# Will this change to a Trainium2 kernel pass its check?

The kernel runs 3 model parts in a row (vith, stable3, phimoe) on the 8 cores of one Trainium2 chip. It is written with Tile and Bass and kept as a source tree under src/, which a build step joins into one file. The check builds it, runs it in the instruction-level simulator with the race detector on, and compares the outputs with a reference. The source before the change passes.

## The change

~~~diff
--- a/src/common/sems.py
+++ b/src/common/sems.py
@@ -11,7 +11,7 @@
     "hn",
     "gate",
     "xo",
-    "r_mix", "r_h20", "r_h21", "r_h22",
+    "r_mix", "r_h20", "r_h20b", "r_h21", "r_h22",
     "r_in0", "r_in1", "r_in2", "r_in3", "r_m",
     "r_n1", "r_n2", "r_h", "r_b", "r_res",
     "r_y00", "r_y01", "r_y02", "r_y10", "r_y11", "r_y20", "r_y21",
--- a/src/schedule.py
+++ b/src/schedule.py
@@ -7,7 +7,7 @@
 from src.vith import order as vith
 def settle(k):
     s, pool = k.s, k.pool
-    vith_sends = (s.t_mix, 2), (s.t_h2, 3), (s.t_n, 2), (s.t_p0, 2), (s.t_p1, 2), (s.t_p2, 2)
+    vith_sends = (s.t_mix, 2), (s.t_h2, 4), (s.t_n, 2), (s.t_p0, 2), (s.t_p1, 2), (s.t_p2, 2)
     other_sends = (s.t_q0, 4), (s.t_q1, 4), (s.t_h, 1), (s.t_m, 1), (s.t_y, 9), (s.t_cr, 3), (s.hello, 1)
     for sem, n in vith_sends + other_sends:
         pool.wait_ge(sem, SENT * n)
--- a/src/vith/mlp.py
+++ b/src/vith/mlp.py
@@ -8,22 +8,23 @@
     return (k.t.hid0, k.t.hid1)[g % 2]
 def part(k, m):
     return ((k.t.part0[:], k.s.t_p0), (k.t.part1[:], k.s.t_p1), (k.t.part2[:], k.s.t_p2))[m % 3]
-def up(k, g, u, f, a, d):
+def up(k, g, u, f, a, d, i=None):
     s, T, pe = k.s, k.t, k.pe
-    ps = k.pa[a % 2][:, 0, :256]
+    cols = slice(0, 256) if g else slice(i * 128, i * 128 + 128)
+    ps = k.pa[a % 2][:, 0, cols]
     if f == 0:
         if g:
             pe.wait_ge((s.r_h21, s.r_h22)[g - 1], GAIN)
         pe.wait_ge(s.ld[N["w_up"] % 16], 16 * (N["w_up"] // 16 + 1))
     pe.wait_ge(s.a_free, max(a - 1, 0))
     for j in range(KT):
-        if g == f == 0 and j in (0, 4, 8):
-            pe.wait_ge((s.a_free, s.d_free)[j > 0], (a, d - 1, d)[j // 4])
-        tokens = T.all2[:, u, :, j].rearrange("p r i q -> p i r q") if g else first_group(k)[:, j]
+        if g == f == 0 and j in (0, 4):
+            pe.wait_ge(*((s.d_free, d) if j else (s.a_free, a)))
+        tokens = T.all2[:, u, :, j].rearrange("p r i q -> p i r q") if g else first_group(k)[:, j, cols]
         op = pe.matmul(ps, T.w_up[:, j, f::HID], tokens, start=j == 0, stop=j == KT - 1)
     op.then_inc(s.a_full, 1)
     k.act.wait_ge(s.a_full, a + 1)
-    k.act.activation(hidden(k, g)[:, f, :], ps, FN.Gelu_apprx_tanh, bias=col(k, "b_up", f)).then_inc(s.a_free, 1)
+    k.act.activation(hidden(k, g)[:, f, cols], ps, FN.Gelu_apprx_tanh, bias=col(k, "b_up", f)).then_inc(s.a_free, 1)
     return a + 1
 def down(k, g, i, a, d, after_a, between=None):
     s, T, pe = k.s, k.t, k.pe
--- a/src/vith/norm2.py
+++ b/src/vith/norm2.py
@@ -38,9 +38,10 @@
             op.then_inc((s.a_free, s.d_free)[j == 9], 1)
     return a + 1, d + 1
 def send_first(k, n):
-    u = GROUPS[0]
-    k.pool.wait_ge(k.s.n_xn, n + 1)
-    push(k, k.t.h2r[:], k.t.h2[32 * u : 32 * u + 32, :], k.s.r_h20, k.s.t_h2, repeat="R (i p) n -> S (R p) i n", sizes={"i": 2})
+    s, lo = k.s, 32 * GROUPS[0]
+    k.pool.wait_ge(s.n_xn, n + 1)
+    for i, recv in enumerate((s.r_h20, s.r_h20b)):
+        push(k, k.t.h2r[:, i], k.t.h2[lo + 16 * i : lo + 16 * i + 16, :], recv, s.t_h2, repeat="R p n -> S (R p) n")
 def send(k, after_a, after_d):
     s, T = k.s, k.t
     k.pool.wait_ge(s.a_free, after_a)
@@ -49,28 +50,25 @@
         push(k, T.all2[:, u], T.h2T[:, u], recv, s.t_h2, repeat="R p j i q -> S p R j i q")
 def first_group(k):
     return k.t.all2[:, GROUPS[0]].rearrange("p r j i q -> p (r j i q)").rearrange("p (j n) -> p j n", j=10)
-def first_columns(k, a, d):
+def first_columns(k, i, a, d):
     s, T, pe = k.s, k.t, k.pe
-    pe.wait_ge(s.r_h20, GAIN)
-    out = first_group(k)
+    pe.wait_ge((s.r_h20, s.r_h20b)[i], GAIN)
+    out = first_group(k)[:, :, i * 128 : i * 128 + 128]
     for js, eng, free, full, n, slot in (
         (range(4), k.act, s.a_free, s.a_full, a, k.pa[a % 2]),
-        (range(4, 8), k.dve, s.d_free, s.d_full, d, k.pd[d % 2]),
-        (range(8, 10), k.dve, s.d_free, s.d_full, d + 1, k.pd[(d + 1) % 2]),
+        (range(4, 10), k.dve, s.d_free, s.d_full, d, k.pd[d % 2]),
     ):
+        place = [slot[:, x // 4, x % 4 * 128 : x % 4 * 128 + 128] for x in range(6)]
         pe.wait_ge(free, max(n - 1, 0))
-        for x, j in enumerate(js):
-            for i in range(2):
-                lo = x % 2 * 256 + i * 128
-                op = pe.matmul(slot[:, x // 2, lo : lo + 128], T.h2r[:, i, j::10], T.eye[:], start=True, stop=True)
+        for ps, j in zip(place, js):
+            op = pe.matmul(ps, T.h2r[:, i, j::10], T.eye[:], start=True, stop=True)
         op.then_inc(full, 1)
         eng.wait_ge(full, n + 1)
-        for x, j in enumerate(js):
-            ps = slot[:, x // 2, x % 2 * 256 : x % 2 * 256 + 256]
+        for ps, j in zip(place, js):
             if eng is k.act:
                 op = eng.activation(out[:, j], ps, FN.Identity, scale=col(k, "g_m", j), bias=col(k, "b_m", j))
             else:
                 op = eng.tensor_scalar(out[:, j], ps, col(k, "g_m", j), col(k, "b_m", j), OP.mult, OP.add)
         op.then_inc(free, 1)
-    return a + 1, d + 2
+    return a + 1, d + 1
 
--- a/src/vith/order.py
+++ b/src/vith/order.py
@@ -142,9 +142,7 @@
     some = k.t.raw3[:, 0, 0].rearrange("p j c -> p (j c)")[:, :512]
     warm.keep_d(k, d, some, 12)
     warm.table(k, FN.Gelu_apprx_tanh)
-    for j in range(4, 6):
-        weights.combine(k, j)
-    a, d = norm2.first_columns(k, a, d)
+    a, d = norm2.first_columns(k, 0, a, d)
     k.pe.wait_ge(k.s.a_free, a - 1)
     for _ in range(3):
         k.pe.matmul(k.pa[a % 2][:, 0, :], k.t.eye[:], some, start=True, stop=True)
@@ -154,13 +152,18 @@
     finish.give_credit(k, g, d)
     return d
 def mlp_groups(k, a, d, y0):
-    for f in range(HID):
-        a = mlp.up(k, 0, GROUPS[0], f, a, d)
-    weights.combine(k, 6)
+    held = []
+    for i in range(2):
+        if i:
+            a, d = norm2.first_columns(k, 1, a, d)
+        for f in range(HID):
+            a = mlp.up(k, 0, GROUPS[0], f, a, d, i)
+            if (i, f) in ((0, 2), (1, 1), (1, 3)):
+                weights.combine(k, 4 + i + f // 3)
+        held.append(a)
     phimoe_load.middle(k, a)
-    held = a
     for i in range(2):
-        a, d = mlp.down(k, 0, i, a, d, held)
+        a, d = mlp.down(k, 0, i, a, d, held[i])
         mlp.send(k, 0, i, a, d)
     for f in range(HID):
         a = mlp.up(k, 1, GROUPS[1], f, a, d)
~~~

## Review

The change splits the first group's h2 exchange into two halves with a new semaphore r_h20b, and reorders the first-group up steps. This read asks how src/vith/norm2.py stands before the change: who fills h2, who waits for n_xn, and how slots a and d are counted.

~~~text
$ cat -n src/vith/norm2.py | sed -n '1,80p'
1	from src.common import norm
2	from src.common.consts import col
3	from src.common.exchange import GAIN, push
4	from src.common.flip import blocks, flip
5	from src.common.stream import N
6	from src.common.types import FN, OP
7	from src.vith.config import GROUPS
8	ROWS = slice(0, 96)
9	def part(k, n, cols, after_d):
10	    k.dve.wait_ge(k.s.d_free, after_d)
11	    return norm.part(k, n, k.t.x1[:], ROWS, 1280, range(cols.start // 320, cols.stop // 320))
12	def rows(k, n, last):
13	    norm.root(k, n, ROWS, last)
14	    norm.center(k, n, k.t.x1[:], ROWS, k.t.h2[:])
15	def add_bias(k, n):
16	    s, T, pool = k.s, k.t, k.pool
17	    pool.wait_ge(s.ld[N["b_down"] % 16], 16 * (N["b_down"] // 16 + 1))
18	    pool.wait_ge(s.n_xn, n + 1)
19	    pool.tensor_tensor(T.x1[:], T.x1[:], T.b_down[:], OP.add).then_inc(s.xo, 1)
20	def columns(k, n, a, d):
21	    s, T, pe = k.s, k.t, k.pe
22	    pe.wait_ge(s.n_xn, n + 1)
23	    halves = blocks(k.pa[a % 2], 4, 96), blocks(k.pd[d % 2], 6, 96)
24	    pe.wait_ge(s.a_free, max(a - 1, 0))
25	    flip(k, halves[0], T.h2[:], ROWS, range(4), 10).then_inc(s.a_full, 1)
26	    pe.wait_ge(s.d_free, max(d - 1, 0))
27	    flip(k, halves[1], T.h2[:], ROWS, range(4, 10), 10).then_inc(s.d_full, 1)
28	    k.act.wait_ge(s.colf, 2)
29	    k.act.wait_ge(s.a_full, a + 1)
30	    k.dve.wait_ge(s.d_full, d + 1)
31	    for j in range(10):
32	        ps = (halves[0][:, j] if j < 4 else halves[1][:, j - 4]).rearrange("p (u i q) -> p u i q", u=3, i=2)
33	        if j < 4:
34	            op = k.act.activation(T.h2T[:, :, j], ps, FN.Identity, scale=col(k, "g_m", j), bias=col(k, "b_m", j))
35	        else:
36	            op = k.dve.tensor_scalar(T.h2T[:, :, j], ps, col(k, "g_m", j), col(k, "b_m", j), OP.mult, OP.add)
37	        if j in (3, 9):
38	            op.then_inc((s.a_free, s.d_free)[j == 9], 1)
39	    return a + 1, d + 1
40	def send_first(k, n):
41	    u = GROUPS[0]
42	    k.pool.wait_ge(k.s.n_xn, n + 1)
43	    push(k, k.t.h2r[:], k.t.h2[32 * u : 32 * u + 32, :], k.s.r_h20, k.s.t_h2, repeat="R (i p) n -> S (R p) i n", sizes={"i": 2})
44	def send(k, after_a, after_d):
45	    s, T = k.s, k.t
46	    k.pool.wait_ge(s.a_free, after_a)
47	    k.pool.wait_ge(s.d_free, after_d)
48	    for u, recv in zip(GROUPS[1:], (s.r_h21, s.r_h22)):
49	        push(k, T.all2[:, u], T.h2T[:, u], recv, s.t_h2, repeat="R p j i q -> S p R j i q")
50	def first_group(k):
51	    return k.t.all2[:, GROUPS[0]].rearrange("p r j i q -> p (r j i q)").rearrange("p (j n) -> p j n", j=10)
52	def first_columns(k, a, d):
53	    s, T, pe = k.s, k.t, k.pe
54	    pe.wait_ge(s.r_h20, GAIN)
55	    out = first_group(k)
56	    for js, eng, free, full, n, slot in (
57	        (range(4), k.act, s.a_free, s.a_full, a, k.pa[a % 2]),
58	        (range(4, 8), k.dve, s.d_free, s.d_full, d, k.pd[d % 2]),
59	        (range(8, 10), k.dve, s.d_free, s.d_full, d + 1, k.pd[(d + 1) % 2]),
60	    ):
61	        pe.wait_ge(free, max(n - 1, 0))
62	        for x, j in enumerate(js):
63	            for i in range(2):
64	                lo = x % 2 * 256 + i * 128
65	                op = pe.matmul(slot[:, x // 2, lo : lo + 128], T.h2r[:, i, j::10], T.eye[:], start=True, stop=True)
66	        op.then_inc(full, 1)
67	        eng.wait_ge(full, n + 1)
68	        for x, j in enumerate(js):
69	            ps = slot[:, x // 2, x % 2 * 256 : x % 2 * 256 + 256]
70	            if eng is k.act:
71	                op = eng.activation(out[:, j], ps, FN.Identity, scale=col(k, "g_m", j), bias=col(k, "b_m", j))
72	            else:
73	                op = eng.tensor_scalar(out[:, j], ps, col(k, "g_m", j), col(k, "b_m", j), OP.mult, OP.add)
74	        op.then_inc(free, 1)
75	    return a + 1, d + 2
~~~

Printed: the old first_columns took two d slots and guarded free at n-1; its PSUM slots are taken from k.pa and k.pd, and its matmuls read T.h2r. This read asks how src/vith/order.py counts a and d around first_columns and mlp_groups, and where weights.combine calls sit.

~~~text
$ cat -n src/vith/order.py | sed -n '95,174p'
95	    a = value_rows(1, a)
96	    for n in range(4):
97	        if n < 3:
98	            d = attend.row_max(k, n + 1, 0, d, cols)
99	        if n < 2:
100	            a = held = value_rows((2, 5)[n], a)
101	        d = lifted = attend.lift_part(k, n, d, scored)
102	        if n < 3:
103	            d = attend.row_max(k, n + 1, 1, d, cols)
104	        else:
105	            warm.keep_d(k, d, k.t.qkT[:, 0, :512], 2)
106	        a = attend.weights(k, n, 0, a, lifted)
107	        if n:
108	            d = attend.values(k, n - 1, d, held)
109	            if n == 2:
110	                out_proj.send_mix(k, 0, d)
111	        else:
112	            a = value_rows(3, a)
113	        if n < 3:
114	            d = scored = attend.row_max(k, n + 1, 2, d, cols)
115	        for j in range(1, 3):
116	            a = attend.weights(k, n, j, a, lifted)
117	            if n == 0 and j == 1:
118	                a = value_rows(4, a)
119	        held = a
120	    warm.keep_d(k, d, k.t.qkT[:, 0, :512], 5)
121	    d = attend.values(k, 3, d, held)
122	    return a, d
123	def owner(k, a, d):
124	    out_proj.send_mix(k, 1, d)
125	    warm.keep_d(k, d, k.t.qkT[:, 0, :512], 8)
126	    weights.combine(k, 0)
127	    a, d = out_proj.flip_mix(k, a, d)
128	    warm.keep_d(k, d, k.t.qkT[:, 0, :512], 2)
129	    after = a, d
130	    for j in range(1, 4):
131	        weights.combine(k, j)
132	    for cols in (slice(0, 640), slice(640, 960), slice(960, 1280)):
133	        d = out_proj.project(k, cols, d, *after)
134	        last = norm2.part(k, 6, cols, d)
135	    phimoe_load.first(k, d)
136	    norm2.rows(k, 6, last)
137	    norm2.send_first(k, 6)
138	    a = weights.bias(k, a)
139	    a, d = norm2.columns(k, 6, a, d)
140	    norm2.send(k, a, d)
141	    norm2.add_bias(k, 6)
142	    some = k.t.raw3[:, 0, 0].rearrange("p j c -> p (j c)")[:, :512]
143	    warm.keep_d(k, d, some, 12)
144	    warm.table(k, FN.Gelu_apprx_tanh)
145	    for j in range(4, 6):
146	        weights.combine(k, j)
147	    a, d = norm2.first_columns(k, a, d)
148	    k.pe.wait_ge(k.s.a_free, a - 1)
149	    for _ in range(3):
150	        k.pe.matmul(k.pa[a % 2][:, 0, :], k.t.eye[:], some, start=True, stop=True)
151	    return a, d
152	def fold(k, g, d):
153	    d = finish.fold_group(k, g, d)
154	    finish.give_credit(k, g, d)
155	    return d
156	def mlp_groups(k, a, d, y0):
157	    for f in range(HID):
158	        a = mlp.up(k, 0, GROUPS[0], f, a, d)
159	    weights.combine(k, 6)
160	    phimoe_load.middle(k, a)
161	    held = a
162	    for i in range(2):
163	        a, d = mlp.down(k, 0, i, a, d, held)
164	        mlp.send(k, 0, i, a, d)
165	    for f in range(HID):
166	        a = mlp.up(k, 1, GROUPS[1], f, a, d)
167	        if f % 2 == 0:
168	            weights.combine(k, 7 + f // 2)
169	    held = a
170	    sends = []
171	    for i in range(2):
172	        a, d = mlp.down(k, 1, i, a, d, held, None if i else lambda d: fold(k, 0, d))
173	        if i == 0:
174	            finish.norm_group(k, 7, 0, d)
~~~

The old first_columns in src/vith/norm2.py lines 52 to 75 is known. This read asks what src/vith/mlp.py holds for up, down, send and their waits, since the change alters the columns and the d_free waits in up.

~~~text
$ cat -n src/vith/mlp.py | sed -n '1,80p'
1	from src.common.consts import col
2	from src.common.exchange import GAIN, SENT, scatter_tile
3	from src.common.stream import N
4	from src.common.types import FN
5	from src.vith.config import HID, KT
6	from src.vith.norm2 import first_group
7	def hidden(k, g):
8	    return (k.t.hid0, k.t.hid1)[g % 2]
9	def part(k, m):
10	    return ((k.t.part0[:], k.s.t_p0), (k.t.part1[:], k.s.t_p1), (k.t.part2[:], k.s.t_p2))[m % 3]
11	def up(k, g, u, f, a, d):
12	    s, T, pe = k.s, k.t, k.pe
13	    ps = k.pa[a % 2][:, 0, :256]
14	    if f == 0:
15	        if g:
16	            pe.wait_ge((s.r_h21, s.r_h22)[g - 1], GAIN)
17	        pe.wait_ge(s.ld[N["w_up"] % 16], 16 * (N["w_up"] // 16 + 1))
18	    pe.wait_ge(s.a_free, max(a - 1, 0))
19	    for j in range(KT):
20	        if g == f == 0 and j in (0, 4, 8):
21	            pe.wait_ge((s.a_free, s.d_free)[j > 0], (a, d - 1, d)[j // 4])
22	        tokens = T.all2[:, u, :, j].rearrange("p r i q -> p i r q") if g else first_group(k)[:, j]
23	        op = pe.matmul(ps, T.w_up[:, j, f::HID], tokens, start=j == 0, stop=j == KT - 1)
24	    op.then_inc(s.a_full, 1)
25	    k.act.wait_ge(s.a_full, a + 1)
26	    k.act.activation(hidden(k, g)[:, f, :], ps, FN.Gelu_apprx_tanh, bias=col(k, "b_up", f)).then_inc(s.a_free, 1)
27	    return a + 1
28	def down(k, g, i, a, d, after_a, between=None):
29	    s, T, pe = k.s, k.t, k.pe
30	    m = 2 * g + i
31	    room, sent = part(k, m)
32	    pe.wait_ge(s.ld[N["w_down"] % 16], 16 * (N["w_down"] // 16 + 1))
33	    for c in range(2):
34	        if c and between:
35	            d = between(d)
36	        eng, free, full, n, ring = ((k.act, s.a_free, s.a_full, a, k.pa), (k.dve, s.d_free, s.d_full, d, k.pd))[c]
37	        ps = ring[n % 2]
38	        pe.wait_ge(free, max(n - 1, 0))
39	        for h in range(2):
40	            lo = c * 640 + h * 320
41	            for f in range(HID):
42	                if c == h == 0:
43	                    pe.wait_ge(s.a_free, after_a - HID + 1 + f)
44	                op = pe.matmul(ps[:, h, :320], hidden(k, g)[:, f, i * 128 : i * 128 + 128], T.w_down[:, f, lo : lo + 320], start=f == 0, stop=f == HID - 1)
45	        op.then_inc(full, 1)
46	        eng.wait_ge(full, n + 1)
47	        if m >= 3:
48	            eng.wait_ge(sent, SENT * (m // 3))
49	        out = room[:, c * 640 : c * 640 + 640].rearrange("p (h n) -> p h n", h=2)
50	        (eng.copy if eng is k.act else eng.tensor_copy)(out, ps[:, :, :320]).then_inc(free, 1)
51	    return a + 1, d + 1
52	def send(k, g, i, after_a, after_d):
53	    s = k.s
54	    room, sent = part(k, 2 * g + i)
55	    if g == 2 and i == 0:
56	        k.pool.wait_ge(s.cr0, GAIN)
57	    k.pool.wait_ge(s.a_free, after_a)
58	    k.pool.wait_ge(s.d_free, after_d)
59	    scatter_tile(k, k.t.inbox[:, 1 - g % 2, i], room, (s.r_in0, s.r_in1)[g % 2], sent)
~~~

Read: the up, down and held counts, with down waiting for a_free at after_a - HID + 1 + f. Hazards: push counts, PSUM slot width, combine order, and the h2r and all2 bytes. The change doubles the first pushes to t_h2 and splits them over r_h20 and r_h20b. This read asks what src/common/exchange.py defines for push, GAIN, SENT, and any limit on repeat patterns.

~~~text
$ cat -n src/common/exchange.py | sed -n '1,80p'
1	from src.common.types import ALL
2	GAIN = 16
3	PAIR_GAIN = 32
4	SENT = 16
5	def hello(k):
6	    k.pool.remote_sem_update_broadcast(k.s.hello, k.s.t_cr, bir_kernel_barrier=ALL)
7	def push(k, dst, src, recv, sent, **pattern):
8	    k.pool.remote_dma_broadcast_einops(dst, src, recv, sent, **pattern)
9	def scatter_tile(k, inbox, part, recv, sent):
10	    push(k, inbox, part, recv, sent, rearrange="R (S p) n -> S (R p) n")
11	def credit(k, sem):
12	    k.pool.remote_sem_update_broadcast(sem, k.s.t_cr)
~~~

The change touches h2, h2r, all2, hid0 and t_h2, whose placement is not printed yet. This search asks where each of these names appears in src/, so that neighbours in memory and other writers or readers can be checked.

~~~text
$ grep -rnE 'h2r|\bh2\b|h2T|all2|hid0|t_h2|r_h2' src
src/schedule.py:10:    vith_sends = (s.t_mix, 2), (s.t_h2, 3), (s.t_n, 2), (s.t_p0, 2), (s.t_p1, 2), (s.t_p2, 2)
src/common/sections.py:4:        "qkT P w_o w_up w_down own b_o b_down xo got mix mT h2 h2T x1 all2 h2r hid0 hid1 part0 part1 part2 inbox y0 n1 nT row3 "
src/common/sems.py:14:    "r_mix", "r_h20", "r_h21", "r_h22",
src/common/sems.py:18:    "t_mix", "t_h2", "t_n", "t_h", "t_y", "t_cr",
src/vith/norm2.py:14:    norm.center(k, n, k.t.x1[:], ROWS, k.t.h2[:])
src/vith/norm2.py:25:    flip(k, halves[0], T.h2[:], ROWS, range(4), 10).then_inc(s.a_full, 1)
src/vith/norm2.py:27:    flip(k, halves[1], T.h2[:], ROWS, range(4, 10), 10).then_inc(s.d_full, 1)
src/vith/norm2.py:34:            op = k.act.activation(T.h2T[:, :, j], ps, FN.Identity, scale=col(k, "g_m", j), bias=col(k, "b_m", j))
src/vith/norm2.py:36:            op = k.dve.tensor_scalar(T.h2T[:, :, j], ps, col(k, "g_m", j), col(k, "b_m", j), OP.mult, OP.add)
src/vith/norm2.py:43:    push(k, k.t.h2r[:], k.t.h2[32 * u : 32 * u + 32, :], k.s.r_h20, k.s.t_h2, repeat="R (i p) n -> S (R p) i n", sizes={"i": 2})
src/vith/norm2.py:48:    for u, recv in zip(GROUPS[1:], (s.r_h21, s.r_h22)):
src/vith/norm2.py:49:        push(k, T.all2[:, u], T.h2T[:, u], recv, s.t_h2, repeat="R p j i q -> S p R j i q")
src/vith/norm2.py:51:    return k.t.all2[:, GROUPS[0]].rearrange("p r j i q -> p (r j i q)").rearrange("p (j n) -> p j n", j=10)
src/vith/norm2.py:54:    pe.wait_ge(s.r_h20, GAIN)
src/vith/norm2.py:65:                op = pe.matmul(slot[:, x // 2, lo : lo + 128], T.h2r[:, i, j::10], T.eye[:], start=True, stop=True)
src/vith/mlp.py:8:    return (k.t.hid0, k.t.hid1)[g % 2]
src/vith/mlp.py:16:            pe.wait_ge((s.r_h21, s.r_h22)[g - 1], GAIN)
src/vith/mlp.py:22:        tokens = T.all2[:, u, :, j].rearrange("p r i q -> p i r q") if g else first_group(k)[:, j]
src/vith/plan.py:25:    "h2": (174336, (96, 1280), BF, 2, 2),
src/vith/plan.py:26:    "h2T": (176896, (128, 3, 10, 2, 16), BF, 2, 4),
src/vith/plan.py:28:    "all2": (16384, (128, 3, 8, 10, 2, 16), BF, 2, 4),
src/vith/plan.py:29:    "h2r": (183936, (128, 2, 1280), BF, 2, 3),
src/vith/plan.py:30:    "hid0": (50944, (128, 5, 256), BF, 3, 4),
src/phimoe/load.py:22:            k.sp.wait_ge(k.s.r_h22, GAIN)
~~~

The change moves weights.combine for columns 4, 5 and 6, whose own waits are not printed yet. This search asks where combine is defined and called, and which names its loads or releases share with other files.

~~~text
$ grep -rnE 'combine|raw3|raw\b|s\.comb|w3|\bwc' src
src/stable3/plan.py:3:    "row3": (9856, (128, 2, 480), BF, 2, 7),
src/stable3/plan.py:8:    "raw3": (101376, (128, 3, 2, 10, 320), BF, 0, 3),
src/stable3/plan.py:9:    "w3": (31744, (128, 10, 3, 320), BF, 2, 7),
src/stable3/weights.py:4:def combine(k, j):
src/stable3/weights.py:14:    act.activation(tmp, T.raw3[:, :, 0, j, :], FN.Copy, scale=col(k, "g_s", j)).then_inc(s.cb_a, 1)
src/stable3/weights.py:16:    dve.scalar_tensor_tensor(T.w3[:, j], T.raw3[:, :, 1, j, :], col(k, "g_s", 10 + j), tmp, OP.mult, OP.add).then_inc(s.cb_d, 1)
src/stable3/weights.py:31:            op = pe.matmul(slot[rows, b, :480], T.bcol[:, n, :], T.raw3[:, :, n // 10, n % 10, b * 160 : b * 160 + 160], start=n < 4, stop=n >= 16)
src/stable3/weights.py:34:    act.copy(T.row3[:], slot[:, :, :480]).then_inc(s.a_free, 1)
src/stable3/load.py:14:            load(k, f"{n}{h}", t.raw3[:, i, h], I[f"stable3_w_{n}"][h * 1280 : h * 1280 + 1280, :].rearrange("(p j) n -> p j n", p=128))
src/stable3/qkv.py:36:            pe.matmul(slot[:, u, :320], tokens, T.w3[:, j, x], start=j == 0, stop=False)
src/stable3/qkv.py:40:        op = pe.matmul(slot[:, u, :320], T.rows4[:], T.row3[:, :, x * 160 : x * 160 + 160], start=False, stop=True)
src/common/sections.py:3:        "eye low lowT one_row sel cols colf eps st mv rcp upper one_all zero b_qkv row_qkv bcol_a hT xn w_raw w_qkv xs qk v "
src/common/sections.py:4:        "qkT P w_o w_up w_down own b_o b_down xo got mix mT h2 h2T x1 all2 h2r hid0 hid1 part0 part1 part2 inbox y0 n1 nT row3 "
src/common/sections.py:5:        "bcol rows4 angles raw3 w3 tmp3 alln hn w_o3 gates gates_f chosen chosen_b count route pick pick_g back gates_all "
src/common/sections.py:9:        "eye low lowT sel eps st mv rcp x1 inbox y0 n1 nT row3 rows4 w3 alln hn w_o3 back cs sn P3a0 P3a1 P3b0 P3b1 part3 "
src/common/sections.py:13:        "eye low lowT sel colf eps st mv rcp y0 row3 rows4 w3 hn w_o3 pick w_gate0 w_gate1 w_gate1b w_upm cs sn P3a0 P3a1 "
src/vith/order.py:126:    weights.combine(k, 0)
src/vith/order.py:131:        weights.combine(k, j)
src/vith/order.py:142:    some = k.t.raw3[:, 0, 0].rearrange("p j c -> p (j c)")[:, :512]
src/vith/order.py:146:        weights.combine(k, j)
src/vith/order.py:159:    weights.combine(k, 6)
src/vith/order.py:168:            weights.combine(k, 7 + f // 2)
src/vith/plan.py:8:    "w_raw": (44544, (128, 3, 10, 160), BF, 0, 0),
src/vith/load.py:15:        load(k, f"w_{n}", t.w_raw[:, "qkv".index(n)], I[f"vith_w_{n}"].rearrange("(p j) n -> p j n", p=128))
src/vith/prep.py:15:        out, raw = (x[:, PARTS[part], j] for x in (k.t.w_qkv, k.t.w_raw))
src/vith/prep.py:17:            op = eng.activation(out, raw, FN.Copy, scale=col(k, "g_a", j))
src/vith/prep.py:19:            op = eng.tensor_scalar(out, raw, col(k, "g_a", j), None, OP.mult)
src/vith/prep.py:35:        pe.matmul(slot[rows, 0, :n], t.bcol_a[:, j, :], t.w_raw[:, PARTS[part], j], start=j < 4, stop=j > 5 and j != 8)
src/phimoe/order.py:22:        d = finish.combine(k, i, d)
src/phimoe/finish.py:11:def combine(k, i, d):
~~~

Lines 25 to 30 of src/vith/plan.py place h2r at 183936 with phases 2 to 3 and all2 with 2 to 4, so a phase edge could matter. This read asks what lies at the neighbouring addresses and their phases.

~~~text
$ cat -n src/vith/plan.py | sed -n '1,45p'
1	from src.common.types import BF, F32
2	TENSORS = {
3	    "b_qkv": (2848, (1, 3, 160), BF, 0, 0),
4	    "row_qkv": (3808, (128, 3, 160), BF, 0, 0),
5	    "bcol_a": (4768, (128, 10, 32), BF, 0, 0),
6	    "hT": (16384, (128, 10, 768), BF, 0, 0),
7	    "xn": (31744, (128, 2, 1280), BF, 0, 0),
8	    "w_raw": (44544, (128, 3, 10, 160), BF, 0, 0),
9	    "w_qkv": (54144, (128, 3, 10, 160), BF, 0, 0),
10	    "xs": (190336, (128, 6, 1280), BF, 0, 0),
11	    "qk": (36864, (128, 6, 4, 128), BF, 0, 1),
12	    "v": (63744, (128, 6, 2, 81), BF, 0, 1),
13	    "qkT": (65696, (128, 4, 768), BF, 0, 1),
14	    "P": (16384, (128, 2, 6, 768), BF, 1, 1),
15	    "w_o": (75776, (128, 10, 1280), BF, 0, 2),
16	    "w_up": (139776, (128, 10, 640), BF, 0, 4),
17	    "w_down": (152576, (128, 5, 1280), BF, 0, 4),
18	    "own": (165376, (96, 1280), BF, 0, 2),
19	    "b_o": (205696, (96, 1280), BF, 0, 2),
20	    "b_down": (208256, (96, 1280), BF, 0, 3),
21	    "xo": (190336, (96, 1280), F32, 1, 2),
22	    "got": (167936, (96, 8, 160), BF, 1, 2),
23	    "mix": (170496, (128, 6, 160), BF, 1, 2),
24	    "mT": (172416, (128, 10, 96), BF, 2, 2),
25	    "h2": (174336, (96, 1280), BF, 2, 2),
26	    "h2T": (176896, (128, 3, 10, 2, 16), BF, 2, 4),
27	    "x1": (178816, (96, 1280), F32, 2, 6),
28	    "all2": (16384, (128, 3, 8, 10, 2, 16), BF, 2, 4),
29	    "h2r": (183936, (128, 2, 1280), BF, 2, 3),
30	    "hid0": (50944, (128, 5, 256), BF, 3, 4),
31	    "hid1": (53504, (128, 5, 256), BF, 3, 4),
32	    "part0": (56064, (128, 1280), BF, 3, 4),
33	    "part1": (58624, (128, 1280), BF, 3, 6),
34	    "part2": (61184, (128, 1280), BF, 3, 6),
35	    "inbox": (64256, (128, 2, 2, 1280), BF, 3, 6),
36	    "y0": (183936, (96, 1280), BF, 4, 8),
37	    "n1": (186496, (96, 1280), BF, 4, 5),
38	    "nT": (189056, (128, 2, 10, 32), BF, 3, 6),
39	}
40	FIRST = ["x0a", "x0b", "x1", "w_q", "w_k", "b_q", "b_k", "x2", "x3", "x4", "x5", "w_v", "b_v", "g_a", "b_a"]
41	SECOND = [f"own{t}" for t in range(6)] + ["g_m", "b_m", "b_up", "b_o", "b_down"]
42	W_O = ["w_o0", "w_o1"]
43	THIRD = ["w_up", "w_down"]
~~~

In the change the combine of columns 4 and 5 moves from before first_columns into the first group's up steps, and that of column 6 from after the last of these steps to before it. This read asks what src/stable3/weights.py waits for in combine and bias, and which cb_a and cb_d counts follow from its order.

~~~text
$ cat -n src/stable3/weights.py | sed -n '1,50p'
1	from src.common.consts import COLS, col
2	from src.common.stream import N
3	from src.common.types import FN, OP
4	def combine(k, j):
5	    s, T, act, dve = k.s, k.t, k.act, k.dve
6	    if j == 0:
7	        act.wait_ge(s.colf, 3)
8	        for n in ("q0", "k0", "v0"):
9	            act.wait_ge(s.ld[N[n] % 16], 16 * (N[n] // 16 + 1))
10	        for n in ("q1", "k1", "v1"):
11	            dve.wait_ge(s.ld[N[n] % 16], 16 * (N[n] // 16 + 1))
12	    act.wait_ge(s.cb_d, max(j - 1, 0))
13	    tmp = T.tmp3[:, j % 2].rearrange("p (s c) -> p s c", s=3)
14	    act.activation(tmp, T.raw3[:, :, 0, j, :], FN.Copy, scale=col(k, "g_s", j)).then_inc(s.cb_a, 1)
15	    dve.wait_ge(s.cb_a, j + 1)
16	    dve.scalar_tensor_tensor(T.w3[:, j], T.raw3[:, :, 1, j, :], col(k, "g_s", 10 + j), tmp, OP.mult, OP.add).then_inc(s.cb_d, 1)
17	def bias_columns(k):
18	    n = N["b_s"]
19	    k.dve.wait_ge(k.s.ld[n % 16], 16 * (n // 16 + 1))
20	    lo = COLS["b_s"][0]
21	    k.dve.tensor_copy(k.t.bcol[:, :, 0], k.t.cols[:, lo : lo + 20])
22	def bias(k, a):
23	    s, T, pe, act, slot = k.s, k.t, k.pe, k.act, k.pa[a % 2]
24	    pe.wait_ge(s.colf, 3)
25	    for n in ("q0", "q1", "k0", "k1", "v0", "v1"):
26	        pe.wait_ge(s.ld[N[n] % 16], 16 * (N[n] // 16 + 1))
27	    pe.wait_ge(s.a_free, max(a - 1, 0))
28	    for b in range(2):
29	        for n in range(20):
30	            rows = slice(32 * (n % 4), 32 * (n % 4) + 32)
31	            op = pe.matmul(slot[rows, b, :480], T.bcol[:, n, :], T.raw3[:, :, n // 10, n % 10, b * 160 : b * 160 + 160], start=n < 4, stop=n >= 16)
32	    op.then_inc(s.a_full, 1)
33	    act.wait_ge(s.a_full, a + 1)
34	    act.copy(T.row3[:], slot[:, :, :480]).then_inc(s.a_free, 1)
35	    return a + 1
~~~

Read: combine orders 0 to 9 by cb_d and cb_a; h2r at 183936 shares bytes with y0 and n1 of src/vith/plan.py lines 36 and 37. This search asks how the semaphores and PSUM rings are allocated.

~~~text
$ grep -rnE 'NAMES|semaphore|psum|PSUM|\bpa\b *=|\bpd\b *=|queue|engines' src
src/common/arena.py:26:    k.pa, k.pd = ([nc.alloc_psum_tensor(f"{r}{i}", [128, 2, 512], mybir.dt.float32) for i in range(2)] for r in ("pa", "pd"))
src/common/sems.py:1:NAMES = (
src/common/kernel.py:4:from src.common.sems import NAMES
src/common/kernel.py:9:    k.s = SimpleNamespace(**{n: tc.alloc_semaphore(n) for n in NAMES})
src/common/kernel.py:10:    k.s.ld = [tc.alloc_semaphore(f"ld{i}") for i in range(16)]
src/phimoe/further.py:7:    T, pa, pd = k.t, k.pa, k.pd
~~~

y0 and n1 overlay h2r, whose second half is now read by PE later than before; fold_group and norm_group are the calls in question. This read asks which engine writes y0 and n1 and behind which waits, to compare with the PE reads of h2r half 1.

~~~text
$ cat -n src/vith/finish.py | sed -n '1,45p'
1	from src.common import norm
2	from src.common.exchange import GAIN, credit, push
3	from src.common.flip import blocks, flip
4	from src.common.fold import fold
5	from src.vith.config import GROUPS
6	def fold_group(k, g, d):
7	    s, T = k.s, k.t
8	    u = GROUPS[g]
9	    rows = slice(32 * u, 32 * u + 32)
10	    k.pe.wait_ge(s.cst_d, 2)
11	    k.dve.wait_ge(s.xo, 2)
12	    add, out = (lambda c, x=x: x[rows, 320 * c : 320 * c + 320] for x in (T.x1, T.y0))
13	    return fold(k, d, T.inbox[:, 1 - g % 2], 0, 320, (s.r_in0, s.r_in1)[g % 2], 2 * GAIN * (g // 2 + 1), add, out)
14	def give_credit(k, g, after_d):
15	    k.pool.wait_ge(k.s.d_free, after_d)
16	    if g == 0:
17	        credit(k, k.s.cr0)
18	def send_rows(k, y0, u, after_d):
19	    k.pool.wait_ge(k.s.d_free, after_d)
20	    dst = y0[:, :].rearrange("(i r p) n -> i r p n", r=8, p=16)
21	    push(k, dst, k.t.y0[32 * u : 32 * u + 32, :], (k.s.r_y00, k.s.r_y01, k.s.r_y02)[u], k.s.t_y, repeat="R (i p) n -> S i R p n", sizes={"i": 2})
22	def norm_group(k, n, g, after_d):
23	    u = GROUPS[g]
24	    rows = slice(32 * u, 32 * u + 32)
25	    k.dve.wait_ge(k.s.d_free, after_d)
26	    x, out = k.t.y0[rows, :], k.t.n1[rows, :]
27	    norm.root(k, n, rows, norm.whole(k, n, x, rows), 3)
28	    norm.center(k, n, x, rows, out)
29	def flip_group(k, n, g, d):
30	    s, T, u = k.s, k.t, GROUPS[g]
31	    rows = slice(32 * u, 32 * u + 32)
32	    out = blocks(k.pd[d % 2], 10, 32)
33	    k.pe.wait_ge(s.n_xn, n + 1)
34	    k.pe.wait_ge(s.d_free, max(d - 1, 0))
35	    flip(k, out, T.n1[:], rows, range(10), 10).then_inc(s.d_full, 1)
36	    k.dve.wait_ge(s.d_full, d + 1)
37	    k.dve.tensor_copy(T.nT[:, g], out).then_inc(s.d_free, 1)
38	    k.pool.wait_ge(s.d_free, d + 1)
39	    push(k, T.alln[:, g], T.nT[:, g], (s.r_n1, s.r_n2)[g], s.t_n, repeat="R p j n -> S p R j n")
40	    return d + 1
~~~

For group 0, fold_group passes r_in0 to the fold helper and norm_group waits for d_free; both write over the h2r bytes, and the engine that writes y0 is in the fold helper. This read asks which waits the fold helper places before the first write of y0.

~~~text
$ cat -n src/common/fold.py | sed -n '1,40p'
1	from src.common.types import OP
2	def chunk(c):
3	    return slice(32 * c, 32 * c + 32)
4	def sums(k, slot, inbox, lo, width, last=True):
5	    for i in range(2):
6	        for c in range(4):
7	            cols = slice(lo + c * width, lo + c * width + width)
8	            op = k.pe.matmul(slot[chunk(c), 0, :width], k.t.sel[:, i, :], inbox[:, i, cols], start=i == 0, stop=i == 1 and last)
9	    return op
10	def fold(k, d, inbox, lo, width, recv, arrivals, add, out):
11	    s, pe, dve, slot = k.s, k.pe, k.dve, k.pd[d % 2]
12	    pe.wait_ge(recv, arrivals)
13	    pe.wait_ge(s.d_free, max(d - 1, 0))
14	    sums(k, slot, inbox, lo, width).then_inc(s.d_full, 1)
15	    dve.wait_ge(s.d_full, d + 1)
16	    for c in range(4):
17	        op = dve.tensor_tensor(out(c), slot[chunk(c), 0, :width], add(c), OP.add)
18	    op.then_inc(s.d_free, 1)
19	    return d + 1
~~~

fold.py writes y0 on dve after d_full, which follows the PE sums in PE order, so h2r half 1 is read first. What remains open is the semaphore pool size and the library limits for a 16-row source.

## Verdict

1. The change sends group 0 of h2 as two 16-row pushes (r_h20, r_h20b), and transposes and multiplies each half separately.
2. Semaphores: each half has its own receive semaphore with one GAIN; t_h2 gets four sends, and settle waits for four.
3. PSUM: pa and pd are [128, 2, 512] (arena.py line 26). Four act blocks of 128 fill bank 0 and six dve blocks use both banks. A slot is reused after free reaches n-1, and down keeps that rule. d still rises by two in total and a by twelve instead of six, so the parity is kept.
4. SBUF: half 1 writes columns 128 to 255 of first_group's view of all2 and of hid0 while half 0 uses 0 to 127. up of group 0 with f == 0 waits for a_free a and d_free d; down waits with held[i].
5. y0 and n1 reuse the h2r bytes (plan.py lines 29, 36, 37). fold.py lines 12 to 17 make dve write after PE sums, which follow the h2r reads in PE order.
6. combine keeps the order 4, 5, 6, then 7 to 9; act waits for cb_d j-1, raised by earlier dve work, so no cycle arises.
7. The largest risk is a library limit on the 16-row source or the extra semaphore. No line read settles it, so it stays open, but likely harmless given the similar pushes.

Forecast: passes.

## The check

~~~text
tile_stack_vith_stable3_phimoe.py: 45 modules, 1803 lines
Relative error of output 0 in the simulator: 3.505e-03
Relative error of output 1 in the simulator: 5.006e-03
Relative error of output 2 in the simulator: 6.035e-03
1 passed
~~~

## What the pass rests on

The check answered that the changed kernel passes, with relative errors of 3.505e-03, 5.006e-03 and 6.035e-03. The safety of half 1 rests on the wait for r_h20b. Does the check fail when PE waits for r_h20 before both halves?

The wait of first_columns(1) for r_h20b guards the bytes of h2r[:, 1], which the second push of each core in send_first writes. PE reads those bytes in its matmuls of half 1. With r_h20 in both halves, the second wait is already met by the arrivals of half 0, so nothing read orders the remote writes of half 1 before the PE reads. The race detector should report these two accesses, even if the bytes have landed in time during the five up steps of half 0.

~~~diff
--- a/src/vith/norm2.py
+++ b/src/vith/norm2.py
@@ -52,7 +52,7 @@
     return k.t.all2[:, GROUPS[0]].rearrange("p r j i q -> p (r j i q)").rearrange("p (j n) -> p j n", j=10)
 def first_columns(k, i, a, d):
     s, T, pe = k.s, k.t, k.pe
-    pe.wait_ge((s.r_h20, s.r_h20b)[i], GAIN)
+    pe.wait_ge(s.r_h20, GAIN)
     out = first_group(k)[:, :, i * 128 : i * 128 + 128]
     for js, eng, free, full, n, slot in (
         (range(4), k.act, s.a_free, s.a_full, a, k.pa[a % 2]),
~~~

Data race: the race detector stops the run with RaceCondition between the remote DMA write into h2r half 1 and the PE matmul of first_columns(1) that reads h2r.

~~~text
tile_stack_vith_stable3_phimoe.py: 45 modules, 1803 lines
E   concourse.bass_interp.WorkerRaceCondition: Worker process crashed during simulation: 1 (exit code 1), 3 (exit code 1), 4 (exit code 1), 5 (exit code 1), 6 (exit code 1), 7 (exit code 1), 8 (exit code 1)
E   Worker 1 raised bass_rust.RaceCondition: Multi-core race on timed_kernel/h2r_135: prior op issued by core 0, current op issued by core 0 (detected on core 0)
E   READ(timed_kernel/h2r_135) without proper synchronization with prior op WRITE(timed_kernel/h2r_135) that updates r_h20b to 2, but this READ only waited on r_h20b >= 0.
E   Prior Instruction I-1366 :  PL RemoteDMABroadcastHostgenTriggerAnt out=[dt.bfloat16@timed_kernel/h2r_135_set+1280:[[2560, 128], [1, 1280]]] in=[dt.bfloat16@timed_kernel/h2_131_set+61440:[[1280, 16], [1, 1280]]] contiguous_bytes=2560 remote_sem=126 remote_sem_name=r_h20b local_sem_update=SyncUpdate(sync_type='semaphore', id=147, ant_name='t_h2', update_mode='sem-add-imm', update_value=16, update_reg=None) src_stride_d=0 src_stride_i=262144 src_stride_j=0 dst_stride_s=4194304 dst_stride_i=262144 dst_stride_j=0 dim_i=16 dim_j=1 dst_shared=False cce=0 cce_dtype=0 replica_group_size=8 port_peer_only=False  layer=timed_kernel
E   Current Instruction I-1568 :  PE Matmult wait:S[a_free]>=46 out=[dt.float32@pa1_set:[[1024, 128], [1, 128]]] in=[dt.bfloat16@timed_kernel/eye_94_set:[[128, 128], [1, 128]], dt.bfloat16@timed_kernel/h2r_135_set+1280:[[2560, 128], [10, 128]]] start_tensor_calc=True stop_tensor_calc=True tile_size=(128, 128) tile_position=(0, 0)  layer=timed_kernel
E   Prior WRITE AP: PhysicalAccessPattern(ap=[[2560, 16], [1, 1280]], offset=1280, dtype=dt.bfloat16, dynamic_ap_info=None, memref='timed_kernel/h2r_135', memsetref='timed_kernel/h2r_135_set', shape_register=None, bass_ap=None)
E   Current READ AP: PhysicalAccessPattern(ap=[[2560, 128], [10, 128]], offset=1280, dtype=dt.bfloat16, dynamic_ap_info=None, memref='timed_kernel/h2r_135', memsetref='timed_kernel/h2r_135_set', shape_register=None, bass_ap=None)
E   Shadow view of prior WRITE:735
E   Shadow view of current READ:895
E   Prior Instruction Traceback:
E     File "test_sim_stack_vith_stable3_phimoe.py", line 1161, in test_tile_stack_vith_stable3_phimoe
E       _rtest()
E     File "test_sim_stack_vith_stable3_phimoe.py", line 867, in test_tile_stack_vith_stable3_phimoe
E       _ret = tile_stack_vith_stable3_phimoe_kernel(tc, ins, outs)
E     File "src/main.py:13, in tile_stack_vith_stable3_phimoe_kernel
E       schedule__run(common_kernel__open_kernel(tc, ins, outs))
E     File "src/schedule.py:30, in schedule__run
E       a, d = vith_order__owner(k, a, d)
E     File "src/vith/order.py:137, in vith_order__owner
E       vith_norm2__send_first(k, 6)
E     File "src/vith/norm2.py:44, in vith_norm2__send_first
E       common_exchange__push(k, k.t.h2r[:, i], k.t.h2[lo + 16 * i : lo + 16 * i + 16, :], recv, s.t_h2, repeat="R p n -> S (R p) n")
E     File "src/common/exchange.py:8, in common_exchange__push
E       k.pool.remote_dma_broadcast_einops(dst, src, recv, sent, **pattern)
E     File "concourse/bass.py", line 830, in remote_dma_broadcast_einops
E   Current Instruction Traceback:
E     File "test_sim_stack_vith_stable3_phimoe.py", line 1161, in test_tile_stack_vith_stable3_phimoe
E       _rtest()
E     File "test_sim_stack_vith_stable3_phimoe.py", line 867, in test_tile_stack_vith_stable3_phimoe
E       _ret = tile_stack_vith_stable3_phimoe_kernel(tc, ins, outs)
E     File "src/main.py:13, in tile_stack_vith_stable3_phimoe_kernel
E       schedule__run(common_kernel__open_kernel(tc, ins, outs))
E     File "src/schedule.py:31, in schedule__run
E       a, d = vith_order__mlp_groups(k, a, d, y0[1])
E     File "src/vith/order.py:158, in vith_order__mlp_groups
E       a, d = vith_norm2__first_columns(k, 1, a, d)
E     File "src/vith/norm2.py:64, in vith_norm2__first_columns
E       op = pe.matmul(ps, T.h2r[:, i, j::10], T.eye[:], start=True, stop=True)
E   caused by RuntimeError: in instruction I-1568: OpDebugInfo(OpDebugInfoData { op_name: None, tensorizer_id: None, filename: Some("tile_stack_vith_stable3_phimoe.py"), lineno: Some(1234), bass_funcname: Some("vith_norm2__first_columns"), kernel_name: Some("test_tile_stack_vith_stable3_phimoe:timed_kernel"), 
E   (The other workers' errors are in this exception's `raised`, and on stderr.)
1 failed
~~~

## Why

In src/vith/norm2.py the changed send_first fills each half of h2r by a push with its own receive semaphore: r_h20 for half 0 and r_h20b for half 1. first_columns waits for the semaphore of the half that its PE matmuls read. The changed kernel passed. With r_h20 awaited before both halves, the run ended in RaceCondition: core 0's matmul of half 1 read h2r bytes written by a push that raises r_h20b, while the read had waited only for r_h20b >= 0. That run isolates this wait; no run isolates the PSUM slots, the column split or the moved combine calls. In the versions that passed, PE waited for the semaphore of the push that wrote the h2r bytes before reading them; the version whose half 1 waited for another push's semaphore failed.

Read before the verdict: src/vith/norm2.py:1-80, src/vith/order.py:95-174, src/vith/mlp.py:1-80, src/common/exchange.py:1-80, src/vith/plan.py:1-45, src/stable3/weights.py:1-50, src/vith/finish.py:1-45, src/common/fold.py:1-40.
